# Will this change to a Trainium2 kernel pass its check?

The kernel runs 3 model parts in a row (dino, conformer, roberta) on the 8 cores of one Trainium2 chip. It is written with Tile and Bass and kept as a source tree under src/, which a build step joins into one file. The check builds it, runs it in the instruction-level simulator with the race detector on, and compares the outputs with a reference. The source before the change passes.

## The change

~~~diff
--- a/src/common/exchange.py
+++ b/src/common/exchange.py
@@ -33,8 +33,8 @@
         assert self.used == len(self.cc.sems)
         self.manager.__exit__(None, None, None)
 class Swap(Exchange):
-    def __init__(self, env, landing, entry=PAIR, more=0):
-        super().__init__(env, entry, landing, len(landing) + more)
+    def __init__(self, env, landing, sends, entry=PAIR):
+        super().__init__(env, entry, landing, sends)
     def swap(self, src, dst):
         self.send({1: (ALL, [(src, dst)])}, [dst])
 class Share(Exchange):
--- a/src/common/norms.py
+++ b/src/common/norms.py
@@ -4,20 +4,24 @@
     env.nc.vector.tensor_scalar_add(safe[:rows, :], var, eps)
     env.nc.gpsimd.tensor_tensor(out=rstd[:rows, :], in0=safe[:rows, :], in1=env.consts.minus_half[:rows, :], op=ALU.pow)
     return rstd[:rows, :]
-def statistics(env, parts, rows, eps):
-    nc, n = env.nc, len(parts)
-    st = env.stat("ln_parts", 6 * n)
-    for i, part in enumerate(parts):
-        nc.vector.bn_stats(out=st[:rows, 6 * i : 6 * i + 6], in_=part)
-    mv = env.stat("ln_mv", 2)
-    nc.vector.bn_aggr(out=mv[:rows, :], in_=st[:rows, :])
-    return mv[:rows, 0:1], rsqrt(env, mv[:rows, 1:2], eps, rows)
+class Moments:
+    def __init__(self, env, rows, parts, eps):
+        self.env, self.rows, self.eps, self.taken = env, rows, eps, 0
+        self.stats = env.stat("ln_parts", 6 * parts)
+    def take(self, part):
+        at = 6 * self.taken
+        self.env.nc.vector.bn_stats(out=self.stats[: self.rows, at : at + 6], in_=part)
+        self.taken += 1
+    def finish(self):
+        env, rows = self.env, self.rows
+        mv = env.stat("ln_mv", 2)
+        env.nc.vector.bn_aggr(out=mv[:rows, :], in_=self.stats[:rows, : 6 * self.taken])
+        return mv[:rows, 0:1], rsqrt(env, mv[:rows, 1:2], self.eps, rows)
 def normalize(env, pairs, mean, rstd, rows):
     nc = env.nc
     shift = env.stat("ln_shift", 1)
-    if len(pairs) > 1:
-        nc.vector.tensor_scalar(out=shift[:rows, :], in0=mean, scalar1=rstd, scalar2=-1.0, op0=ALU.mult, op1=ALU.mult)
-        nc.scalar.activation(out=pairs[1][0], in_=pairs[1][1], func=ACT.Identity, bias=shift[:rows, :], scale=rstd)
+    nc.vector.tensor_scalar(out=shift[:rows, :], in0=mean, scalar1=rstd, scalar2=-1.0, op0=ALU.mult, op1=ALU.mult)
+    nc.scalar.activation(out=pairs[1][0], in_=pairs[1][1], func=ACT.Identity, bias=shift[:rows, :], scale=rstd)
     out, x = pairs[0]
     nc.vector.tensor_scalar(out=out, in0=x, scalar1=mean, scalar2=rstd, op0=ALU.subtract, op1=ALU.mult)
 
--- a/src/common/sums.py
+++ b/src/common/sums.py
@@ -8,9 +8,9 @@
         self.recv = env.arena.sb(name + "_recv", [128, width], BF16, recv_at)
     def landing(self):
         return self.recv[: self.rows, :]
-    def product(self, lhsT, weights, bias, evac, per=8):
+    def product(self, lhsT, weights, bias, exchange, evac, each, per=4):
         env, nc, r = self.env, self.env.nc, self.rows
-        self.send = env.arena.sb(self.name + "_send", [128, self.width], BF16, self.send_at)
+        send = env.arena.sb(self.name + "_send", [128, self.width], BF16, self.send_at)
         self.acc = []
         for n in range(self.blocks):
             cols = slice(512 * n, 512 * n + 512)
@@ -22,10 +22,16 @@
                 last = some[-1] == len(weights) - 1
                 accumulate(nc, acc[:r, :], ((lhsT(kc), weights[kc][:, cols]) for kc in some), start=False, stop=last)
                 if last:
-                    evac(n, self.send[:r, cols], acc[:r, :])
+                    evac(n, send[:r, cols], acc[:r, :])
+                    if each:
+                        exchange.swap(send[:r, cols], self.recv[:r, cols])
+                    elif n == self.blocks - 1:
+                        exchange.swap(send[:r, :], self.recv[:r, :])
                 yield
-    def swap(self, exchange):
-        exchange.swap(self.send[: self.rows, :], self.landing())
+    def join(self, n):
+        env, r = self.env, self.rows
+        recv = self.recv[:r, 512 * n : 512 * n + 512]
+        accumulate(env.nc, self.acc[n][:r, :], [(env.consts.ident[:r, :r], recv)], start=False, more=True)
 def alternate(env, scale=None):
     def evac(n, out, psum):
         if n % 2 == 0:
--- a/src/common/weave.py
+++ b/src/common/weave.py
@@ -11,4 +11,9 @@
 def chain(*stages):
     for stage in stages:
         yield from stage
+def take(stage, count):
+    for _ in range(count):
+        if next(stage, "end") == "end":
+            return
+        yield
 
--- a/src/conformer/layer.py
+++ b/src/conformer/layer.py
@@ -1,9 +1,9 @@
-from src.common.env import BF16, F32
+from src.common.env import ACT, BF16, F32
 from src.common.exchange import Share, Swap
 from src.common.linear import accumulate
 from src.common.stream import names
 from src.common.sums import Sum, alternate, chunks_of
-from src.common.weave import chain, run, weave
+from src.common.weave import chain, run, take, weave
 from src.conformer import config as c, plan as p
 from src.conformer.attention import Attention
 from src.conformer.conv import Depthwise, Halo, diagonals, gated
@@ -27,8 +27,7 @@
         return [Sum(self.env, "c_sum", 128, c.WIDTH, p.SUMS[t], self.plan.send[t], self.plan.recv[t]) for t in range(2)]
     def rows(self, s, swap, lhsT, name, chunks, bias, scale):
         weights = chunks_of(self.env, "c_" + name, chunks, 4)
-        yield from s.product(lhsT, weights, self.bias[bias], alternate(self.env, scale), per=4)
-        s.swap(swap)
+        return s.product(lhsT, weights, self.bias[bias], swap, alternate(self.env, scale), each=True)
     def next_h(self, i):
         return self.tile("h", [128, c.CHUNKS, c.FRAMES], self.plan.h[i])
     def start(self, x_in):
@@ -37,14 +36,16 @@
     def mlp(self, name, h, settled, new, gain, bias, x_in=(None, None), cols=None):
         env = self.env
         hidden = self.tile("hid", [128, c.HIDDEN // 128, c.FRAMES], self.plan.hidden)
-        run(weave(up(self, h, hidden, name, 0), settled, (0, 5, 6, 7, 12, 13)))
+        run(weave(up(self, h, hidden, name, 0), settled, (0, 1, 3, 6, 12, 13)))
         sums = self.sums()
-        swap = Swap(env, [s.landing() for s in sums])
+        swap = Swap(env, [s.landing() for s in sums], 4)
         run(up(self, h, hidden, name, 1, last=True))
+        env.nc.scalar.preload_act_table(ACT.Exp)
         out = [self.rows(sums[t], swap, lambda kc, t=t: hidden[:, kc, 128 * t : 128 * t + 128], f"w_{name}down", c.HIDDEN // 128, f"b_{name}down", 0.5) for t in range(2)]
         run(out[0])
         steps = [settle(self, sums[t], t, 0.5, new, gain, bias, (p.FLIP_DOWN, p.FLIP_NEXT)[t], x_in[t], cols) for t in range(2)]
-        run(weave(out[1], steps[0], (0, 3, 4, 5, 6, 7)))
+        early = chain(steps[0], take(steps[1], 1))
+        run(weave(out[1], early, (0, 0, 1, 3, 6, 7)))
         swap.close()
         env.stream.done(*names(f"c_w_{name}down", 4))
         return steps[1]
@@ -55,21 +56,22 @@
         self.q = self.tile("q", [128, 2, c.HEADS, 128], plan.q)
         share = Share(env, [self.k[:], self.v[:]], 2)
         first = chain(turned(self, h, 0, "k", self.k[:, 0, 0]), self.values(h, 0))
-        run(weave(first, settled, (0, 1, 2, 3, 4, 4)))
+        run(weave(first, settled, (0, 1, 3, 3)))
         self.share(share, 0)
         run(turned(self, h, 1, "k", self.k[:, 0, 1]), self.values(h, 1))
         self.share(share, 1)
         share.close()
         env.stream.done("c_w_k0", "c_w_v0")
         sums = self.sums()
-        swap = Swap(env, [s.landing() for s in sums])
+        swap = Swap(env, [s.landing() for s in sums], 4)
         run(turned(self, h, 0, "q", self.q[:, 0]), turned(self, h, 1, "q", self.q[:, 1]))
         env.stream.done("c_w_q0")
         mix = self.tile("mix", [128, c.HEADS, c.FRAMES], plan.mix)
         run(Attention(self, mix, 0).steps())
         out = [self.rows(sums[t], swap, lambda kc, t=t: mix[:, kc, 128 * t : 128 * t + 128], "w_o", c.HEADS, "b_o", 1.0) for t in range(2)]
         side = chain(out[0], settle(self, sums[0], 0, 1.0, new, "g_c", "b_c", p.FLIP_ATTEND))
-        run(weave(chain(Attention(self, mix, 1).steps(), out[1]), side, (0, 0, 2, 4, 5, 6, 7, 8)))
+        run(weave(chain(Attention(self, mix, 1).steps(), out[1]), side, (0, 0, 2, 2, 4, 5, 8, 8)))
+        env.nc.scalar.preload_act_table(ACT.Silu)
         swap.close()
         env.stream.done("c_w_o0")
         return settle(self, sums[1], 1, 1.0, new, "g_c", "b_c", p.FLIP_NEXT)
@@ -87,13 +89,13 @@
         env, plan = self.env, self.plan
         u = self.tile("u", [128, c.GROUPS, c.FRAMES + 2 * c.REACH], plan.u)
         u2 = self.tile("u2", [128, c.GROUPS, c.FRAMES], plan.u2)
-        run(weave(gated(self, h, u, 0), settled, (0, 0, 1, 1, 2, 2)))
+        run(weave(gated(self, h, u, 0), settled, (0, 0, 0, 1, 2, 2)))
         halo = Halo(self, u)
         run(gated(self, h, u, 1))
         env.stream.done("c_w_pw10", "c_w_pw11")
         halo.send()
         tiles = [Depthwise(self, u, u2, t) for t in range(2)]
-        swap = Swap(env, [d.other[:] for d in tiles])
+        swap = Swap(env, [d.other[:] for d in tiles], 2)
         halo.place()
         for d in tiles:
             d.taps()
@@ -101,7 +103,7 @@
         swap.close()
         run(tiles[0].norm())
         sums = self.sums()
-        swap = Swap(env, [s.landing() for s in sums])
+        swap = Swap(env, [s.landing() for s in sums], 4)
         out = [self.rows(sums[t], swap, lambda kc, t=t: u2[:, kc, 128 * t : 128 * t + 128], "w_pw2", c.GROUPS, "b_pw2", 1.0) for t in range(2)]
         run(weave(out[0], tiles[1].norm(), (0, 1)))
         steps = [settle(self, sums[t], t, 1.0, new, "g_f2", "b_f2", (p.FLIP_DOWN, p.FLIP_NEXT)[t]) for t in range(2)]
--- a/src/conformer/settle.py
+++ b/src/conformer/settle.py
@@ -1,26 +1,34 @@
-from src.common.env import ALU, BF16
 from src.common.flip import flip, scaled
-from src.common.norms import normalize, statistics
+from src.common.env import ALU
+from src.common.norms import Moments, normalize
 from src.conformer import config as c
-def add_sum(layer, s, t, x_in, scale):
+def add_sum(layer, s, t, x_in, scale, moments):
     nc, x = layer.env.nc, layer.x[t]
-    for n in range(2):
-        cols = slice(512 * n, 512 * n + 512)
+    blocks = [slice(512 * n, 512 * n + 512) for n in range(2)]
+    for n, cols in enumerate(blocks):
         nc.vector.scalar_tensor_tensor(out=x[:, cols], in0=s.acc[n][:], scalar=scale, in1=x_in[:, cols], op0=ALU.mult, op1=ALU.add)
-    yield
-    nc.vector.tensor_add(x[:], x[:], s.recv[:])
-    yield
-def norm(layer, x, t, new, gain, bias, banks, cols=None):
+        yield
+    for n, cols in enumerate(blocks):
+        nc.vector.tensor_add(x[:, cols], x[:, cols], s.recv[:, cols])
+        moments.take(x[:, cols])
+        if n == 0:
+            yield
+def norm(layer, x, t, new, gain, bias, banks, cols=None, moments=None):
     env, cols = layer.env, cols or layer.cols
     parts = [x[:, 512 * n : 512 * n + 512] for n in range(2)]
-    mean, rstd = statistics(env, parts, 128, c.EPS)
-    yield
+    if moments is None:
+        moments = Moments(env, 128, 2, c.EPS)
+        for part in parts:
+            moments.take(part)
+    mean, rstd = moments.finish()
     xn = layer.tile("xn", [128, c.WIDTH], layer.plan.normed[t])
     normalize(env, [(xn[:, 512 * n : 512 * n + 512], parts[n]) for n in range(2)], mean, rstd, 128)
+    yield
     def evac(j, psum, on_act):
         scaled(env, new[:, j, 128 * t : 128 * t + 128], psum, cols.col(gain, j), cols.col(bias, j), on_act)
     yield from flip(env, xn, 128, c.CHUNKS, banks, evac)
 def settle(layer, s, t, scale, new, gain, bias, banks, x_in=None, cols=None):
-    yield from add_sum(layer, s, t, x_in or layer.x[t], scale)
-    yield from norm(layer, layer.x[t], t, new, gain, bias, banks, cols)
+    moments = Moments(layer.env, 128, 2, c.EPS)
+    yield from add_sum(layer, s, t, x_in or layer.x[t], scale, moments)
+    yield from norm(layer, layer.x[t], t, new, gain, bias, banks, cols, moments)
 
--- a/src/dino/layer.py
+++ b/src/dino/layer.py
@@ -1,14 +1,14 @@
 from concourse import bass
-from src.common.env import BF16, F32
+from src.common.env import ACT, BF16, F32
 from src.common.exchange import Share, Swap
 from src.common.stream import names
-from src.common.sums import Sum, chunks_of
-from src.common.weave import chain, run, weave
+from src.common.sums import Sum, alternate, chunks_of
+from src.common.weave import chain, run, take, weave
 from src.dino import config as c, plan as p, project
 from src.dino.attention import Attention
 from src.dino.ffn import up
 from src.dino.plan import Plan, Vectors
-from src.dino.settle import add_sum, norm, send_scaled
+from src.dino.settle import add_sum, norm, settle
 class Layer:
     def __init__(self, env):
         self.env, self.plan = env, Plan()
@@ -29,11 +29,10 @@
     def sums(self):
         plan = self.plan
         return [Sum(self.env, "d_sum", rows, c.WIDTH, p.SUMS[t], plan.send[t], plan.recv[t]) for t, (_, rows) in enumerate(c.TILES)]
-    def rows(self, s, t, swap, acts, name, chunks, bias, scale):
+    def rows(self, s, t, swap, acts, name, chunks, bias):
         first, rows = c.TILES[t]
         weights = chunks_of(self.env, "d_" + name, chunks, 3 if chunks == c.HALF_CHUNKS else 4)
-        yield from s.product(lambda kc: acts[:, kc, first : first + rows], weights, self.vectors.bias[bias], send_scaled(self, t, scale), per=4)
-        s.swap(swap)
+        return s.product(lambda kc: acts[:, kc, first : first + rows], weights, self.vectors.bias[bias], swap, alternate(self.env), each=t < 2)
     def attend(self):
         env, plan = self.env, self.plan
         self.cols = self.vectors.pack.flip()
@@ -63,37 +62,37 @@
     def project_out(self, mix):
         env, plan = self.env, self.plan
         attention = [Attention(self, mix, t) for t in range(3)]
-        run(attention[0].steps())
+        run(*(a.steps() for a in attention))
+        env.nc.scalar.preload_act_table(ACT.Silu)
         sums = self.sums()
-        swap = Swap(env, [s.landing() for s in sums])
-        out = [self.rows(sums[t], t, swap, mix, "w_o", c.HALF_CHUNKS, "b_o", "ls_a") for t in range(3)]
+        swap = Swap(env, [s.landing() for s in sums], 7)
+        out = [self.rows(sums[t], t, swap, mix, "w_o", c.HALF_CHUNKS, "b_o") for t in range(3)]
         h = self.tile("h", [128, c.CHUNKS, c.TOKENS], plan.h)
-        settle = [chain(add_sum(self, sums[t], t, self.x[t], self.x[t]), norm(self, self.x[t], t, h, "g_m", "b_m")) for t in range(3)]
+        steps = [settle(self, sums[t], t, "ls_a", h, "g_m", "b_m") for t in range(3)]
         run(out[0])
-        run(weave(chain(attention[1].steps(), attention[2].steps()), settle[0], (4, 8)))
-        run(out[1], out[2])
+        run(weave(chain(out[1], out[2]), steps[0], (2, 4, 6, 7, 11)))
         swap.close()
         env.stream.done(*names("d_w_o", 2))
-        return h, settle
-    def mlp(self, h, settle):
+        return h, steps
+    def mlp(self, h, steps):
         env, plan = self.env, self.plan
         hidden = self.tile("hid", [128, c.HIDDEN // 128, c.TOKENS], plan.hidden)
         first = chain(*(up(self, h, hidden, b, *c.SPANS[0]) for b in range(2)))
-        run(weave(first, chain(*settle[1:]), (0, 0, 1, 2, 3, 4, 5, 6, 6)))
+        run(weave(first, chain(*steps[1:]), (0, 0, 0, 1, 2, 3, 3, 3, 4, 5, 6, 6)))
         for b in range(2):
             run(up(self, h, hidden, b, *c.SPANS[1]))
             env.stream.done(f"d_w_gate{b}", f"d_w_up{b}")
         sums = self.sums()
-        swap = Swap(env, [s.landing() for s in sums])
+        swap = Swap(env, [s.landing() for s in sums], 7)
         for b in range(2, c.BLOCKS):
             run(up(self, h, hidden, b, 0, c.TOKENS))
             env.stream.done(f"d_w_gate{b}", f"d_w_up{b}")
-        out = [self.rows(sums[t], t, swap, hidden, "w_down", c.HIDDEN // 128, "b_down", "ls_m") for t in range(3)]
+        out = [self.rows(sums[t], t, swap, hidden, "w_down", c.HIDDEN // 128, "b_down") for t in range(3)]
         self.y = [self.tile(f"y{t}", [128, c.WIDTH], plan.y[t]) for t in range(3)]
-        settle = [add_sum(self, sums[t], t, self.x[t], self.y[t]) for t in range(3)]
+        ends = [add_sum(self, sums[t], t, "ls_m", self.y[t]) for t in range(3)]
         run(out[0])
-        run(weave(out[1], settle[0], (1, 4)))
-        return out[2], settle[1], settle[2], swap
+        run(weave(out[1], ends[0], (0, 2, 3)))
+        return out[2], ends[1], ends[2], swap
     def close(self, swap):
         swap.close()
         self.env.stream.done(*names("d_w_down", 4))
--- a/src/dino/settle.py
+++ b/src/dino/settle.py
@@ -1,28 +1,35 @@
 from src.common.env import ALU
 from src.common.flip import flip, scaled
-from src.common.norms import normalize, statistics
+from src.common.norms import Moments, normalize
 from src.dino import config as c, plan as p
-def send_scaled(layer, t, name):
-    rows = c.TILES[t][1]
-    def evac(n, out, psum):
-        ls = layer.vectors.scale[name][:rows, 512 * n : 512 * n + 512]
-        layer.env.nc.vector.tensor_tensor(out=out, in0=psum, in1=ls, op=ALU.mult)
-    return evac
-def add_sum(layer, s, t, x_in, out):
+def add_sum(layer, s, t, scale, out, moments=None):
     nc, rows, x = layer.env.nc, c.TILES[t][1], layer.x[t]
-    nc.gpsimd.tensor_add(x[:rows, :], x_in[:rows, :], s.send[:rows, :])
-    yield
-    nc.vector.tensor_add(out[:rows, :], x[:rows, :], s.recv[:rows, :])
-    yield
-def norm(layer, x, t, h, gain, bias):
+    for n in range(3):
+        cols, acc = slice(512 * n, 512 * n + 512), s.acc[n][:rows, :]
+        s.join(n)
+        nc.vector.tensor_tensor(out=acc, in0=acc, in1=layer.vectors.scale[scale][:rows, cols], op=ALU.mult)
+        nc.vector.tensor_add(out[:rows, cols], x[:rows, cols], acc)
+        if moments:
+            moments.take(out[:rows, cols])
+        if n < 2:
+            yield
+def norm(layer, x, t, h, gain, bias, moments=None):
     env = layer.env
     first, rows = c.TILES[t]
-    mean, rstd = statistics(env, [x[:rows, 512 * n : 512 * n + 512] for n in range(3)], rows, c.EPS)
-    yield
+    if moments is None:
+        moments = Moments(env, rows, 3, c.EPS)
+        for n in range(3):
+            moments.take(x[:rows, 512 * n : 512 * n + 512])
+    mean, rstd = moments.finish()
     xn = layer.tile("xn", [128, c.WIDTH], layer.plan.normed[t])
     cut = 896
     normalize(env, [(xn[:rows, :cut], x[:rows, :cut]), (xn[:rows, cut:], x[:rows, cut:])], mean, rstd, rows)
+    yield
     def evac(j, psum, on_act):
         scaled(env, h[:, j, first : first + rows], psum, layer.cols.col(gain, j), layer.cols.col(bias, j), on_act)
     yield from flip(env, xn, rows, c.CHUNKS, p.FLIP, evac)
+def settle(layer, s, t, scale, h, gain, bias):
+    moments = Moments(layer.env, c.TILES[t][1], 3, c.EPS)
+    yield from add_sum(layer, s, t, scale, layer.x[t], moments)
+    yield from norm(layer, layer.x[t], t, h, gain, bias, moments)
 
--- a/src/roberta/layer.py
+++ b/src/roberta/layer.py
@@ -1,4 +1,4 @@
-from src.common.env import BF16
+from src.common.env import ACT, BF16
 from src.common.exchange import Swap
 from src.common.stream import names
 from src.common.sums import Sum, alternate, chunks_of
@@ -24,12 +24,12 @@
         self.q = self.tile("q", [128, c.HALF_CHUNKS, c.TOKENS], plan.q)
         self.v = self.tile("v", [128, 2, c.HALF], plan.v)
         first = chain(keys(self, h, 0), values(self, h, 0), queries(self, h, 0))
-        run(weave(first, settled, (0, 2, 3, 4, 5, 5)))
+        run(weave(first, settled, (0, 2, 5, 5)))
         run(keys(self, h, 1), values(self, h, 1))
         if beside:
             beside()
         sums = self.sums()
-        swap = Swap(env, [s.landing() for s in sums])
+        swap = Swap(env, [s.landing() for s in sums], 4)
         env.stream.done(*names(self.key("w_k"), 1), *names(self.key("w_v"), 1))
         mix = self.tile("mix", [128, c.HALF_CHUNKS, c.TOKENS], plan.mix)
         attention = [Attention(self, mix, t) for t in range(2)]
@@ -38,22 +38,23 @@
         self.out = [self.rows(sums[t], swap, lambda kc, t=t: mix[:, kc, 128 * t : 128 * t + 128], "w_o", c.HALF_CHUNKS, "b_o") for t in range(2)]
         new = self.tile("h", [128, c.CHUNKS, c.TOKENS], plan.h[1])
         side = chain(self.out[0], settle(self, sums[0], h, new, 0, "g_a", "b_a", p.FLIP_ATTEND))
-        run(weave(chain(attention[1].steps(), self.out[1]), side, (0, 0, 2, 4, 5, 6, 7, 8)))
+        run(weave(chain(attention[1].steps(), self.out[1]), side, (0, 0, 2, 2, 4, 5, 8, 8)))
+        env.nc.scalar.preload_act_table(ACT.Gelu_apprx_tanh)
         swap.close()
         env.stream.done(*names(self.key("w_o"), 1))
         return new, settle(self, sums[1], h, new, 1, "g_a", "b_a", p.FLIP_NEXT)
     def mlp_half(self, h, settled, open_swap):
         env, plan = self.env, self.plan
         hidden = self.tile("hid", [128, c.HIDDEN // 128, c.TOKENS], plan.hidden)
-        run(weave(up(self, h, hidden, 0), settled, (0, 5, 6, 7, 12, 13)))
+        run(weave(up(self, h, hidden, 0), settled, (0, 1, 3, 6, 12, 13)))
         sums = self.sums()
         swap = open_swap([s.landing() for s in sums])
         run(up(self, h, hidden, 1, last=True))
+        env.nc.scalar.preload_act_table(ACT.Exp)
         out = [self.rows(sums[t], swap, lambda kc, t=t: hidden[:, kc, 128 * t : 128 * t + 128], "w_down", c.HIDDEN // 128, "b_down") for t in range(2)]
         run(out[0])
         return sums, swap, out[1]
     def rows(self, s, swap, lhsT, name, chunks, bias):
         weights = chunks_of(self.env, self.key(name), chunks, 4)
-        yield from s.product(lhsT, weights, self.bias[bias], alternate(self.env), per=4)
-        s.swap(swap)
+        return s.product(lhsT, weights, self.bias[bias], swap, alternate(self.env), each=True)
 
--- a/src/roberta/model.py
+++ b/src/roberta/model.py
@@ -1,7 +1,7 @@
 from src.common.env import BF16
 from src.common.exchange import Swap
 from src.common.outputs import Collect
-from src.common.weave import run, weave
+from src.common.weave import chain, run, take, weave
 from src.roberta import config as c
 from src.roberta.layer import Layer
 from src.roberta.plan import FLIP_DOWN, FLIP_NEXT, Plan, Vectors
@@ -20,13 +20,14 @@
             if not last:
                 self.next = Vectors(env, plan, i + 1)
             mid, settled = layer.attention_half(h, settled, None if i else beside)
-            sums, swap, out = layer.mlp_half(mid, settled, self.open_last if last else lambda landing: Swap(env, landing))
+            sums, swap, out = layer.mlp_half(mid, settled, self.open_last if last else lambda landing: Swap(env, landing, 4))
             if not last:
                 h = layer.tile("h", [128, c.CHUNKS, c.TOKENS], plan.h[0])
                 steps = [settle(layer, sums[t], mid, h, t, "g_m", "b_m", (FLIP_DOWN, FLIP_NEXT)[t]) for t in range(2)]
             else:
                 steps = [finish(layer, sums[t], mid, t, self.store) for t in range(2)]
-            run(weave(out, steps[0], (0, 3, 4, 5, 6, 7)))
+            early = chain(steps[0], take(steps[1], 1))
+            run(weave(out, early, (0, 0, 1, 3, 6, 7)))
             if not last:
                 swap.close()
             env.stream.done(*(layer.key("w_down") + str(j) for j in range(4)))
@@ -36,7 +37,7 @@
     def open_last(self, landing):
         env, out = self.env, self.env.outs[2]
         land = env.arena.sb("r_land", [128, 3, 2, c.WIDTH], BF16, self.plan.landing)
-        swap = Swap(env, [*landing, land[:]], entry=None, more=1)
+        swap = Swap(env, [*landing, land[:]], 6, entry=None)
         self.collect = Collect(env, swap, lambda p, t: land[:, p - 1, t, :], lambda p, t: out[256 * p + 128 * t : 256 * p + 128 * t + 128, :])
         return swap
     def store(self, t, y):
--- a/src/roberta/settle.py
+++ b/src/roberta/settle.py
@@ -1,38 +1,36 @@
-from src.common.env import ALU, BF16
+from src.common.env import ALU
 from src.common.flip import flip, scaled
 from src.common.linear import accumulate
-from src.common.norms import normalize, statistics
+from src.common.norms import Moments, normalize
 from src.roberta import config as c
-def complete(layer, s, h, t):
-    env, nc = layer.env, layer.env.nc
-    ident, tokens = env.consts.ident[:], slice(128 * t, 128 * t + 128)
-    for j in range(c.CHUNKS):
-        accumulate(nc, s.acc[j // 4][:, 128 * (j % 4) : 128 * (j % 4) + 128], [(h[:, j, tokens], ident)], start=False, stop=False, more=True)
-    yield
+def normed(layer, s, h, t):
+    env, tokens = layer.env, slice(128 * t, 128 * t + 128)
+    ident, moments = env.consts.ident[:], Moments(env, 128, 2, c.EPS)
     for n in range(2):
-        accumulate(nc, s.acc[n][:], [(ident, s.recv[:, 512 * n : 512 * n + 512])], start=False, stop=True, more=True)
+        for j in range(4):
+            out = s.acc[n][:, 128 * j : 128 * j + 128]
+            accumulate(env.nc, out, [(h[:, 4 * n + j, tokens], ident)], start=False, stop=False, more=True)
+        yield
+    for n in range(2):
+        s.join(n)
+        moments.take(s.acc[n][:])
+        if n == 0:
+            yield
+    mean, rstd = moments.finish()
+    xn = layer.tile("xn", [128, c.WIDTH], layer.plan.normed[t])
+    normalize(env, [(xn[:, 512 * n : 512 * n + 512], s.acc[n][:]) for n in range(2)], mean, rstd, 128)
+    layer.xn = xn
     yield
 def settle(layer, s, h, new, t, gain, bias, banks):
-    env = layer.env
-    yield from complete(layer, s, h, t)
-    mean, rstd = statistics(env, [a[:] for a in s.acc], 128, c.EPS)
-    yield
-    xn = layer.tile("xn", [128, c.WIDTH], layer.plan.normed[t])
-    normalize(env, [(xn[:, 512 * n : 512 * n + 512], s.acc[n][:]) for n in range(2)], mean, rstd, 128)
+    yield from normed(layer, s, h, t)
     def evac(j, psum, on_act):
-        scaled(env, new[:, j, 128 * t : 128 * t + 128], psum, layer.cols.col(gain, j), layer.cols.col(bias, j), on_act)
-    yield from flip(env, xn, 128, c.CHUNKS, banks, evac)
+        scaled(layer.env, new[:, j, 128 * t : 128 * t + 128], psum, layer.cols.col(gain, j), layer.cols.col(bias, j), on_act)
+    yield from flip(layer.env, layer.xn, 128, c.CHUNKS, banks, evac)
 def finish(layer, s, h, t, store):
-    env, nc = layer.env, layer.env.nc
-    yield from complete(layer, s, h, t)
-    mean, rstd = statistics(env, [a[:] for a in s.acc], 128, c.EPS)
-    yield
-    xn = layer.tile("xn", [128, c.WIDTH], layer.plan.normed[t])
-    normalize(env, [(xn[:, 512 * n : 512 * n + 512], s.acc[n][:]) for n in range(2)], mean, rstd, 128)
-    yield
+    nc, last = layer.env.nc, layer.vectors.last
+    yield from normed(layer, s, h, t)
     y = layer.tile(f"y{t}", [128, c.WIDTH], layer.plan.y[t])
-    last = layer.vectors.last
-    nc.vector.tensor_tensor(out=y[:], in0=xn[:], in1=last["g_m"][:], op=ALU.mult)
+    nc.vector.tensor_tensor(out=y[:], in0=layer.xn[:], in1=last["g_m"][:], op=ALU.mult)
     nc.vector.tensor_tensor(out=y[:], in0=y[:], in1=last["b_m"][:], op=ALU.add)
     store(t, y)
     yield
--- a/src/schedule.py
+++ b/src/schedule.py
@@ -15,13 +15,13 @@
     env.stream = Stream(env, layout.RING.start, layout.RING.size)
     env.stream.add(dino_plan.loads(env.ins) + conformer_plan.loads(env) + roberta_plan.loads(env.ins))
     env.stream.pump()
-    h, settle = dino.project_out(dino.attend())
+    h, steps = dino.project_out(dino.attend())
     conformer = Conformer(env)
-    last, *settle, swap = dino.mlp(h, settle)
+    last, *ends, swap = dino.mlp(h, steps)
     conformer.settle_vectors()
-    run(weave(last, settle[0], (3, 6)))
+    run(weave(last, ends[0], (0, 2, 3)))
     dino.close(swap)
-    run(settle[1])
+    run(ends[1])
     first_output(env, dino.y)
     first = conformer.start(dino.y)
     run(first[0])
~~~

## Review

The change rewrites exchange counts, Sum.product, settle weaves and PSUM accumulations. How does Sum in src/common/sums.py lay out its banks, blocks and accumulators, which join now rewrites?

~~~text
$ cat -n src/common/sums.py | sed -n '1,60p'
1	from src.common.env import BF16, F32
2	from src.common.linear import accumulate
3	class Sum:
4	    def __init__(self, env, name, rows, width, banks, send_at, recv_at):
5	        self.env, self.name, self.rows, self.width, self.banks = env, name, rows, width, banks
6	        self.blocks = width // 512
7	        self.send_at = send_at
8	        self.recv = env.arena.sb(name + "_recv", [128, width], BF16, recv_at)
9	    def landing(self):
10	        return self.recv[: self.rows, :]
11	    def product(self, lhsT, weights, bias, evac, per=8):
12	        env, nc, r = self.env, self.env.nc, self.rows
13	        self.send = env.arena.sb(self.name + "_send", [128, self.width], BF16, self.send_at)
14	        self.acc = []
15	        for n in range(self.blocks):
16	            cols = slice(512 * n, 512 * n + 512)
17	            acc = env.arena.ps(self.name + "_acc", [128, 512], F32, self.banks[n])
18	            self.acc.append(acc)
19	            nc.tensor.matmul(acc[:r, :], lhsT=env.consts.once[0:1, :r], rhs=bias[0:1, cols], start=True, stop=False)
20	            for k in range(0, len(weights), per):
21	                some = range(k, min(k + per, len(weights)))
22	                last = some[-1] == len(weights) - 1
23	                accumulate(nc, acc[:r, :], ((lhsT(kc), weights[kc][:, cols]) for kc in some), start=False, stop=last)
24	                if last:
25	                    evac(n, self.send[:r, cols], acc[:r, :])
26	                yield
27	    def swap(self, exchange):
28	        exchange.swap(self.send[: self.rows, :], self.landing())
29	def alternate(env, scale=None):
30	    def evac(n, out, psum):
31	        if n % 2 == 0:
32	            env.nc.scalar.mul(out, psum, 1.0 if scale is None else scale)
33	        elif scale is None:
34	            env.nc.vector.tensor_copy(out, psum)
35	        else:
36	            env.nc.vector.tensor_scalar_mul(out, psum, scale)
37	    return evac
38	def chunks_of(env, key, count, per):
39	    out = []
40	    for i in range(count // per):
41	        w = env.stream.get(f"{key}{i}")
42	        out += [w[:, j, :] for j in range(per)]
43	    return out
~~~

sums.py places each acc at the banks given by the plan. Which banks do the dino sums, the flips and the attention hold, and where do send, recv and y lie?

~~~text
$ cat -n src/dino/plan.py | sed -n '1,55p'
1	from src.common import layout
2	from src.common.stream import Load, row_blocks
3	from src.common.vectors import Pack, bias_row, broadcast
4	from src.dino import config as c
5	SUMS = ((0, 1, 2), (3, 4, 5), (0, 1, 2))
6	TURN = (0, 1, 2, 3, 4, 5)
7	SCORES = (0, 3)
8	PFLIP, MIX = 6, 7
9	FLIP = (6, 7)
10	class Plan:
11	    def __init__(self):
12	        main, keys, values = layout.MAIN.again(), layout.KEYS.again(), layout.VALUES.again()
13	        small, spare, row = layout.SMALL.again(), layout.SPARE.again(), 2 * c.WIDTH
14	        self.x = main.several(3, 2 * row)
15	        self.h = main.take(2 * c.CHUNKS * c.TOKENS)
16	        self.scale = {n: main.take(row) for n in ("ls_a", "ls_m")}
17	        self.bias = {n: main.take(row) for n in ("b_o", "b_down")}
18	        self.send, self.recv = main.several(3, row), main.several(3, row)
19	        self.x_in = self.recv
20	        self.k, self.v = keys.take(2 * c.HALF_CHUNKS * c.KEYS), values.take(2 * c.KEY_CHUNKS * c.HALF)
21	        self.q, self.mix = small.several(2, 2 * c.HALF_CHUNKS * c.TOKENS)
22	        self.p, self.extra = small.several(3, 2 * c.KEYS), small.several(c.HEADS // 4, 2 * c.KEYS)
23	        self.flipped = spare.several(3, 2 * c.KEYS)
24	        self.pack_rows, self.cols = spare.take(256), spare.take(512)
25	        self.normed = [spare.take(row), self.flipped[0]]
26	        self.normed.append(self.normed[0])
27	        self.hidden = self.k
28	        values = values.again()
29	        self.y, self.gate = values.several(3, row), values.several(2, 4 * c.TOKENS)
30	def loads(ins):
31	    w = {k[5:]: v for k, v in ins.items() if k.startswith("dino_w_")}
32	    out = []
33	    for name in ("w_k", "w_v", "w_q"):
34	        out += row_blocks("d_" + name, w[name], c.WIDTH, 6)
35	    out += row_blocks("d_w_o", w["w_o"], c.HALF, 3)
36	    for i in range(c.BLOCKS):
37	        for name in ("w_gate", "w_up"):
38	            cols = slice(c.BLOCK * i, c.BLOCK * i + c.BLOCK)
39	            out.append(Load(f"d_{name}{i}", w[name][:, cols].rearrange("(c p) n -> p c n", p=128), (128, c.CHUNKS, c.BLOCK)))
40	    out += row_blocks("d_w_down", w["w_down"], c.HIDDEN, 4)
41	    return out
42	class Vectors:
43	    def __init__(self, env, plan):
44	        ins = {k[5:]: v for k, v in env.ins.items() if k.startswith("dino_")}
45	        names = ("g_a", "b_a", "b_q", "b_k", "b_v", "g_m", "b_m", "b_gate", "b_up")
46	        self.pack = Pack(env, "d_cols", [(n, ins[n][:]) for n in names], plan.pack_rows, plan.cols, FLIP[1], env.nc.scalar)
47	    def later(self, env, plan):
48	        ins = {k[5:]: v for k, v in env.ins.items() if k.startswith("dino_")}
49	        self.scale = {n: broadcast(env, "d_" + n, ins[n][:], at) for n, at in plan.scale.items()}
50	        self.bias = {n: bias_row(env, "d_" + n, ins[n][:], at) for n, at in plan.bias.items()}
~~~

The dino plan gives the sums of t=0 and t=2 the same banks 0 to 2, so on each of these banks the join of t=0 has to be compared with the opening of t=2's acc. How does weave place the side steps?

~~~text
$ cat -n src/common/weave.py | sed -n '1,13p'
1	def run(*stages):
2	    for stage in stages:
3	        for _ in stage:
4	            pass
5	def weave(main, side, at):
6	    for i, _ in enumerate(main):
7	        for _ in range(list(at).count(i)):
8	            next(side, None)
9	        yield
10	    yield from side
11	def chain(*stages):
12	    for stage in stages:
13	        yield from stage
~~~

Weave runs a side step after the main step of its index. In what order do attention, products, settles and exchanges run in src/dino/layer.py, and which tiles do they use?

~~~text
$ cat -n src/dino/layer.py | sed -n '1,80p'
1	from concourse import bass
2	from src.common.env import BF16, F32
3	from src.common.exchange import Share, Swap
4	from src.common.stream import names
5	from src.common.sums import Sum, chunks_of
6	from src.common.weave import chain, run, weave
7	from src.dino import config as c, plan as p, project
8	from src.dino.attention import Attention
9	from src.dino.ffn import up
10	from src.dino.plan import Plan, Vectors
11	from src.dino.settle import add_sum, norm, send_scaled
12	class Layer:
13	    def __init__(self, env):
14	        self.env, self.plan = env, Plan()
15	        self.load_x()
16	        self.vectors = Vectors(env, self.plan)
17	    def tile(self, name, shape, at, dtype=BF16):
18	        return self.env.arena.sb("d_" + name, shape, dtype, at)
19	    def load_x(self):
20	        env = self.env
21	        pair, x = env.rank // 2, env.ins["dino_x"]
22	        first = (pair * c.MAIN, pair * c.MAIN + 128, pair * c.EXTRA + 4 * c.MAIN)
23	        self.x_in = []
24	        for i, (_, rows) in enumerate(c.TILES):
25	            t = self.tile(f"xin{i}", [128, c.WIDTH], self.plan.x_in[i])
26	            env.nc.sync.dma_start(out=t[:rows, :], in_=x[bass.ds(first[i], rows), :])
27	            self.x_in.append(t)
28	        self.x = [self.tile(f"x{i}", [128, c.WIDTH], at, F32) for i, at in enumerate(self.plan.x)]
29	    def sums(self):
30	        plan = self.plan
31	        return [Sum(self.env, "d_sum", rows, c.WIDTH, p.SUMS[t], plan.send[t], plan.recv[t]) for t, (_, rows) in enumerate(c.TILES)]
32	    def rows(self, s, t, swap, acts, name, chunks, bias, scale):
33	        first, rows = c.TILES[t]
34	        weights = chunks_of(self.env, "d_" + name, chunks, 3 if chunks == c.HALF_CHUNKS else 4)
35	        yield from s.product(lambda kc: acts[:, kc, first : first + rows], weights, self.vectors.bias[bias], send_scaled(self, t, scale), per=4)
36	        s.swap(swap)
37	    def attend(self):
38	        env, plan = self.env, self.plan
39	        self.cols = self.vectors.pack.flip()
40	        h = self.tile("h", [128, c.CHUNKS, c.TOKENS], plan.h)
41	        self.k = self.tile("k", [128, c.KEYS * c.HALF_CHUNKS], plan.k)
42	        self.v = self.tile("v", [128, c.KEY_CHUNKS, c.HALF], plan.v)
43	        self.q = self.tile("q", [128, c.HALF_CHUNKS, c.TOKENS], plan.q)
44	        share = Share(env, [self.k[:], self.v[:]], 2)
45	        start = [norm(self, self.x_in[t], t, h, "g_a", "b_a") for t in range(3)]
46	        run(start[0])
47	        run(weave(project.keys(self, h, 0), chain(*start[1:]), (0, 1, 2, 3, 3, 4, 4, 5, 5)))
48	        self.vectors.later(env, plan)
49	        for t in range(3):
50	            rows = c.TILES[t][1]
51	            env.nc.gpsimd.tensor_copy(self.x[t][:rows, :], self.x_in[t][:rows, :])
52	        run(project.keys(self, h, 1))
53	        main, extra = c.key_views(self.k)
54	        flat = lambda ap: ap.rearrange("p c n -> p (c n)")
55	        share.share([lambda s: flat(main[:, s]), lambda s: flat(extra[:, s])], [self.k[:]])
56	        run(*(project.values(self, h, t) for t in range(3)))
57	        share.share([lambda s: flat(self.v[:, 2 * s : 2 * s + 2, :]), lambda s: self.v[s * c.EXTRA : (s + 1) * c.EXTRA, 8, :]], [self.v[:]])
58	        share.close()
59	        env.stream.done(*names("d_w_k", 2), *names("d_w_v", 2))
60	        run(project.queries(self, h, 0), project.queries(self, h, 1))
61	        env.stream.done(*names("d_w_q", 2))
62	        return self.tile("mix", [128, c.HALF_CHUNKS, c.TOKENS], plan.mix)
63	    def project_out(self, mix):
64	        env, plan = self.env, self.plan
65	        attention = [Attention(self, mix, t) for t in range(3)]
66	        run(attention[0].steps())
67	        sums = self.sums()
68	        swap = Swap(env, [s.landing() for s in sums])
69	        out = [self.rows(sums[t], t, swap, mix, "w_o", c.HALF_CHUNKS, "b_o", "ls_a") for t in range(3)]
70	        h = self.tile("h", [128, c.CHUNKS, c.TOKENS], plan.h)
71	        settle = [chain(add_sum(self, sums[t], t, self.x[t], self.x[t]), norm(self, self.x[t], t, h, "g_m", "b_m")) for t in range(3)]
72	        run(out[0])
73	        run(weave(chain(attention[1].steps(), attention[2].steps()), settle[0], (4, 8)))
74	        run(out[1], out[2])
75	        swap.close()
76	        env.stream.done(*names("d_w_o", 2))
77	        return h, settle
78	    def mlp(self, h, settle):
79	        env, plan = self.env, self.plan
80	        hidden = self.tile("hid", [128, c.HIDDEN // 128, c.TOKENS], plan.hidden)
~~~

The placement rule behind the tiles is also open: how does the arena place a new tile on the same bytes or bank as an older one?

~~~text
$ cat -n src/common/arena.py | sed -n '1,26p'
1	BANK = 2048
2	class Arena:
3	    def __init__(self, sbuf, psum):
4	        self.sbuf, self.psum, self.turn = sbuf, psum, {}
5	    def sb(self, name, shape, dtype, at):
6	        return self.sbuf.tile(list(shape), dtype, name=name, offset=at)
7	    def ps(self, name, shape, dtype, bank):
8	        return self.psum.tile(list(shape), dtype, name=name, offset=bank * BANK)
9	    def next(self, places):
10	        i = self.turn.get(tuple(places), 0)
11	        self.turn[tuple(places)] = i + 1
12	        return places[i % len(places)]
13	class Ring:
14	    def __init__(self, start, size):
15	        self.start, self.size, self.head, self.held = start, size, 0, {}
16	    def take(self, key, nbytes):
17	        nbytes = -(-nbytes // 32) * 32
18	        assert nbytes <= self.size
19	        at = self.head if self.head + nbytes <= self.size else 0
20	        if any(lo < at + nbytes and at < hi for lo, hi in self.held.values()):
21	            return None
22	        self.held[key] = (at, at + nbytes)
23	        self.head = at + nbytes
24	        return self.start + at
25	    def give(self, key):
26	        del self.held[key]
~~~

Dino t=0 joins at indices 2, 4 and 6, while out[2] opens banks 0, 1 and 2 at indices 6, 8 and 10. Which banks does dino's up use beside the joins of t=1 and t=2?

~~~text
$ cat -n src/dino/ffn.py | sed -n '1,16p'
1	from src.common.env import ACT, ALU, F32
2	from src.common.linear import accumulate
3	from src.dino import config as c, plan as p
4	def up(layer, h, hidden, block, first, n):
5	    env, nc = layer.env, layer.env.nc
6	    for j in range(c.BLOCK // 128):
7	        m, ps = c.BLOCK // 128 * block + j, []
8	        for name in ("w_gate", "w_up"):
9	            w = env.stream.get(f"d_{name}{block}")
10	            one = env.arena.ps("d_" + name, [128, n], F32, env.arena.next(p.TURN))
11	            accumulate(nc, one[:], ((w[:, kc, 128 * j : 128 * j + 128], h[:, kc, first : first + n]) for kc in range(c.CHUNKS)))
12	            ps.append(one)
13	        gate = env.arena.sb("d_gate", [128, n], F32, env.arena.next(tuple(layer.plan.gate)))
14	        nc.scalar.activation(out=gate[:], in_=ps[0][:], func=ACT.Silu, bias=layer.cols.col("b_gate", m))
15	        nc.vector.scalar_tensor_tensor(out=hidden[:, m, first : first + n], in0=ps[1][:], scalar=layer.cols.col("b_up", m), in1=gate[:], op0=ALU.add, op1=ALU.mult)
16	        yield
~~~

The pools and env.stat decide rotation of the ln_parts statistics. How many buffers does env.stat give a name?

~~~text
$ cat -n src/common/env.py | sed -n '1,26p'
1	from contextlib import ExitStack, contextmanager
2	from concourse import mybir
3	from src.common.arena import Arena
4	BF16, F32 = mybir.dt.bfloat16, mybir.dt.float32
5	ACT = mybir.ActivationFunctionType
6	ALU = mybir.AluOpType
7	AX = mybir.AxisListType
8	ENGINE = mybir.EngineType
9	ORDERED = {ENGINE.PE, ENGINE.Activation, ENGINE.DVE, ENGINE.Pool, ENGINE.SP}
10	class Env:
11	    def __init__(self, tc, ins, outs, arena, small):
12	        self.tc, self.nc, self.ins, self.outs = tc, tc.nc, ins, outs
13	        self.arena, self.small = arena, small
14	        self.rank = tc.nc.sync.partition_id()
15	        self.consts = None
16	        self.stream = None
17	    @classmethod
18	    @contextmanager
19	    def open(cls, tc, ins, outs):
20	        with ExitStack() as stack:
21	            arena = Arena(stack.enter_context(tc.sbuf_pool(name="arena", bufs=1)), stack.enter_context(tc.psum_pool(name="banks", bufs=1)))
22	            small = stack.enter_context(tc.sbuf_pool(name="small", bufs=4))
23	            stack.enter_context(tc.manual_schedule(engines=ORDERED))
24	            yield cls(tc, ins, outs, arena, small)
25	    def stat(self, name, cols, dtype=F32):
26	        return self.small.tile([128, cols], dtype, name=name)
~~~

Open hazard: acc of t=1 and t=2 (banks 3-5, 0-2) against up's turn over banks 0-5, with two tiles in each main step. Which lines in the Tile pages of the docs say what happens to an older tile whose bytes a newer tile with an offset takes?

~~~text
$ grep -rnE 'offset=N|offset=|manual_schedule' docs
(library or docs, not printed)
~~~

The grep pointed to 02-tile.md, lines 48 to 65 and 184, for offset tiles and manual order. What exactly is the wait of a first write, and what follows for a later use of the older tile?

~~~text
$ cat -n docs/trainium-docs/programming-models/02-tile.md | sed -n '46,68p'
(library or docs, not printed)
~~~

The manual order page is needed too. What does the page say of a wait that the written order of an engine cannot satisfy?

~~~text
$ cat -n docs/trainium-docs/programming-models/02-tile.md | sed -n '182,212p'
(library or docs, not printed)
~~~

By 02-tile.md, the first write of a tile placed with offset= waits for the last use of tiles written earlier on its bytes. In a manual_schedule region, the compile ends in a deadlock when an instruction of an ordered engine waits for a slot that nothing but a later-written instruction of that engine frees. How many TURN tiles does project.py take, so where does the turn stand when up begins?

~~~text
$ cat -n src/dino/project.py | sed -n '1,37p'
1	from src.common.env import ACT, F32
2	from src.common.linear import accumulate
3	from src.dino import config as c, plan as p
4	def flipped(layer, h, span, key, bias, outs):
5	    env, nc = layer.env, layer.env.nc
6	    w = [env.stream.get(f"{key}{i}") for i in range(2)]
7	    first, n = c.SPANS[span]
8	    for m in range(c.HALF_CHUNKS):
9	        ps = env.arena.ps("d_proj", [128, n], F32, env.arena.next(p.TURN))
10	        accumulate(nc, ps[:], ((w[kc // 6][:, kc % 6, 128 * m : 128 * m + 128], h[:, kc, first : first + n]) for kc in range(c.CHUNKS)))
11	        for i, (view, at, size) in enumerate(outs):
12	            if (m + i) % 2:
13	                nc.scalar.activation(out=view[:, m, :], in_=ps[:, at - first : at - first + size], func=ACT.Identity, bias=layer.cols.col(bias, m))
14	            else:
15	                nc.vector.tensor_scalar_add(view[:, m, :], ps[:, at - first : at - first + size], layer.cols.col(bias, m))
16	        yield
17	def keys(layer, h, span):
18	    main, extra = c.key_views(layer.k)
19	    outs = [(main[:, 0, :, :128], 0, 128)] if span == 0 else [(main[:, 0, :, 128:], 128, 128), (extra[:, 0], c.MAIN, c.EXTRA)]
20	    return flipped(layer, h, span, "d_w_k", "b_k", outs)
21	def queries(layer, h, span):
22	    first, n = c.SPANS[span]
23	    return flipped(layer, h, span, "d_w_q", "b_q", [(layer.q[:, :, first : first + n], first, n)])
24	def values(layer, h, t):
25	    env, nc = layer.env, layer.env.nc
26	    w = [env.stream.get(f"d_w_v{i}") for i in range(2)]
27	    first, rows = c.TILES[t]
28	    for half in range(2):
29	        cols = slice(384 * half, 384 * half + 384)
30	        ps = env.arena.ps("d_val", [128, 384], F32, env.arena.next(p.TURN))
31	        accumulate(nc, ps[:rows, :], ((h[:, kc, first : first + rows], w[kc // 6][:, kc % 6, cols]) for kc in range(c.CHUNKS)))
32	        out = layer.v[:rows, t if t < 2 else 8, cols]
33	        if half:
34	            nc.scalar.copy(out, ps[:rows, :])
35	        else:
36	            nc.vector.tensor_copy(out, ps[:rows, :])
37	        yield
~~~

The turn is at 0: 12 keys, 6 values, 12 queries. The old dino settle decides whether t=1 and t=2 read acc at all beside up. What did add_sum and norm read, and how many steps did they take?

~~~text
$ cat -n src/dino/settle.py | sed -n '1,27p'
1	from src.common.env import ALU
2	from src.common.flip import flip, scaled
3	from src.common.norms import normalize, statistics
4	from src.dino import config as c, plan as p
5	def send_scaled(layer, t, name):
6	    rows = c.TILES[t][1]
7	    def evac(n, out, psum):
8	        ls = layer.vectors.scale[name][:rows, 512 * n : 512 * n + 512]
9	        layer.env.nc.vector.tensor_tensor(out=out, in0=psum, in1=ls, op=ALU.mult)
10	    return evac
11	def add_sum(layer, s, t, x_in, out):
12	    nc, rows, x = layer.env.nc, c.TILES[t][1], layer.x[t]
13	    nc.gpsimd.tensor_add(x[:rows, :], x_in[:rows, :], s.send[:rows, :])
14	    yield
15	    nc.vector.tensor_add(out[:rows, :], x[:rows, :], s.recv[:rows, :])
16	    yield
17	def norm(layer, x, t, h, gain, bias):
18	    env = layer.env
19	    first, rows = c.TILES[t]
20	    mean, rstd = statistics(env, [x[:rows, 512 * n : 512 * n + 512] for n in range(3)], rows, c.EPS)
21	    yield
22	    xn = layer.tile("xn", [128, c.WIDTH], layer.plan.normed[t])
23	    cut = 896
24	    normalize(env, [(xn[:rows, :cut], x[:rows, :cut]), (xn[:rows, cut:], x[:rows, cut:])], mean, rstd, rows)
25	    def evac(j, psum, on_act):
26	        scaled(env, h[:, j, first : first + rows], psum, layer.cols.col(gain, j), layer.cols.col(bias, j), on_act)
27	    yield from flip(env, xn, rows, c.CHUNKS, p.FLIP, evac)
~~~

Open and unread: conformer and Roberta plans and banks. Does the build stop on the dino bank order?

## Verdict

1. The change moves dino's partner sum into PSUM: join(n) is a PE matmul into s.acc[n], then DVE reads it. Before, src/dino/settle.py lines 11-15 read only send, recv and x, so the acc banks were free after the evacuation.
2. SUMS gives t=1 banks 3-5 and t=2 banks 0-2; up (src/dino/ffn.py line 10) takes two tiles a step from TURN, banks 0-5. The turn is at 0: 12 + 6 + 12 = 30 tiles in project.py, 30 mod 6 = 0.
3. project_out is safe: joins of t=0 follow indices 2, 4, 6; out[2] opens banks 0-2 at 6, 8, 10, and weave runs main first.
4. In mlp, t=1 joins follow index 0 (up took banks 0, 1), and the t=2 joins come after them in the chain. up's matmul of index 0 already needs bank 0, whose older acc has its join(0) written later on PE.
5. 02-tile.md: the first write of a tile placed with offset=, as in arena.py, waits for the last use of tiles written earlier on its bytes; env.py orders PE as written. PE waits on its own later instruction: a cycle, found by the build.
6. Conformer and Roberta banks, unread, stay open; they weigh less than step 4.

Forecast: deadlock.

## The check

~~~text
tile_stack_dino_conformer_roberta.py: 40 modules, 1565 lines
E   concourse.bass_interp.DeadlockException: Deadlock detected!
E   Tile d_w_gate_3319 (needed by I-3320, InstMatmult from src/common/linear.py:4) is waiting for a slot of tag 'offset=0 bytes=2048 bufs=1 align_bytes=32' of pool 'banks' (bufs=1); all of that tag's slots are held by d_sum_acc_3053.
E   Tile w_d_w_up3_3767 (needed by I-3768, InstDMACopy from src/common/stream.py:25) is waiting for a slot of tag 'offset=73728 bytes=12288 bufs=1 align_bytes=32' of pool 'arena' (bufs=1); all of that tag's slots are held by w_d_w_gate0_188.
E   If the tiles on a line above must be live at the same time, raise bufs= for their tag or give some of them another tag.
E   If tiles on the same bytes must be live at the same time, give one of them other bytes, for example with offset= or a larger ring window.
Core 0 deadlocked waiting for tile slot d_w_gate_3319 (space=PSUM, bytes=262144, tag=Some("offset=0 bytes=2048 bufs=1 align_bytes=32_banks_98")) in I-3320
Core 0 deadlocked waiting for tile slot w_d_w_up3_3767 (space=SB, bytes=1572864, tag=Some("offset=73728 bytes=12288 bufs=1 align_bytes=32_arena_95")) in I-3768
(cores stuck: [0]; every core's waits and its program are in check.log)
1 failed
~~~

## Finding the cause

The output names d_w_gate at offset 0 waiting for d_sum_acc, as the verdict had it. The 12 KB stream tile waits on w_gate0, still used by later up steps. Conformer's bank plan is still open: which banks do its sums, flips and turn take, given dino accs now live longer?

~~~text
$ cat -n src/conformer/plan.py | sed -n '1,64p'
1	from concourse import bass
2	from src.common import layout
3	from src.common.stream import Load, col_blocks, row_blocks
4	from src.common.vectors import Pack, bias_row
5	from src.conformer import config as c
6	SUMS = ((0, 1), (2, 3))
7	TURN = (4, 5, 6)
8	SCORES = (4, 6)
9	PFLIP, MIX = 2, 3
10	FLIP = 7
11	FLIP_ATTEND, FLIP_DOWN, FLIP_NEXT = (0, 1), (6, 7), (0, 7)
12	FLIP_CONV = ((6, 7), (6, 7))
13	class Plan:
14	    def __init__(self):
15	        main, keys, values = layout.MAIN.again(), layout.KEYS.again(), layout.VALUES.again()
16	        small, spare, row = layout.SMALL.again(), layout.SPARE.again(), 2 * c.WIDTH
17	        self.x = main.several(2, 2 * row)
18	        self.h = main.several(2, 2 * c.CHUNKS * c.FRAMES)
19	        self.hidden = main.take(2 * c.HIDDEN // 128 * c.FRAMES)
20	        self.send, self.recv, self.normed = main.several(2, row), main.several(2, row), main.several(2, row)
21	        self.q, self.mix = main.several(2, 2 * c.HEADS * c.FRAMES)
22	        self.raw = main.several(2, 2 * c.HALF)
23	        self.straight, self.crossed = main.several(2, 2 * c.HALF)
24	        self.flipped, self.p = main.several(2, 2 * c.KEYS), main.several(3, 2 * c.KEYS)
25	        self.k, self.v = keys.take(2 * c.HEADS * c.KEYS), values.take(2 * c.KEYS // 128 * c.HALF)
26	        self.bias = {n: small.take(row) for n in BIASES}
27	        self.cos, self.sin = small.several(2, 2 * c.FRAMES)
28	        self.swap, self.half_bias = small.take(256), small.take(32)
29	        self.pack_rows, self.cols = small.several(2, 256), small.several(2, 512)
30	        self.turn_rows = small.several(2, 512)
31	        self.diag = spare.take(2 * c.TAPS * c.GROUPS * 128)
32	        keys = keys.again()
33	        self.u = keys.take(2 * c.GROUPS * (c.FRAMES + 2 * c.REACH))
34	        self.edge, self.edges = keys.take(2 * c.GROUPS * 2 * c.REACH), keys.take(2 * 2 * c.GROUPS * 2 * c.REACH)
35	        self.gate, self.u2 = keys.several(2, 4 * c.HALF), keys.take(2 * c.GROUPS * c.FRAMES)
36	        self.half_stats, self.other_stats = keys.several(2, 32), keys.several(2, 32)
37	BIASES = ("b_f1down", "b_o", "b_pw2", "b_f2down")
38	def loads(env):
39	    w = {k[10:]: v for k, v in env.ins.items() if k.startswith("conformer_w_")}
40	    half = env.rank % 2
41	    out = col_blocks("c_w_f1up", w["w_f1up"], c.WIDTH, c.HIDDEN, 512)
42	    out += row_blocks("c_w_f1down", w["w_f1down"], c.HIDDEN, 4)
43	    for name in ("w_k", "w_v", "w_q"):
44	        out += col_blocks("c_" + name, w[name], c.WIDTH, c.HALF, 512)
45	    out += row_blocks("c_w_o", w["w_o"], c.HALF, 4)
46	    for i in range(2):
47	        view = w["w_pw1"][:, bass.ds(half * c.CHANNELS + i * c.WIDTH, c.CHANNELS)].rearrange("(c p) n -> p c n", p=128)
48	        out.append(Load(f"c_w_pw1{i}", view, (128, c.CHUNKS, c.CHANNELS)))
49	    out += row_blocks("c_w_pw2", w["w_pw2"], c.CHANNELS, 4)
50	    out += col_blocks("c_w_f2up", w["w_f2up"], c.WIDTH, c.HIDDEN, 512)
51	    out += row_blocks("c_w_f2down", w["w_f2down"], c.HIDDEN, 4)
52	    return out
53	class Vectors:
54	    def __init__(self, env, plan):
55	        ins = {k[10:]: v for k, v in env.ins.items() if k.startswith("conformer_")}
56	        half = env.rank % 2
57	        names = ("g_f1", "b_f1", "b_f1up", "g_a", "b_a", "b_q", "b_k", "b_v", "g_c", "b_c", "g_dw", "b_dw", "g_f2", "b_f2", "b_f2up")
58	        items = [(n, ins[n][:]) for n in names]
59	        for i, name in enumerate(("b_pw1u", "b_pw1g")):
60	            items.append((name, ins["b_pw1"][bass.ds(half * c.CHANNELS + i * c.WIDTH, c.CHANNELS)]))
61	        self.pack = Pack(env, "c_cols", items, plan.pack_rows[0], plan.cols[0], FLIP)
62	        rest = [(f"tap{j}", ins["taps"][j, :]) for j in range(c.TAPS)] + [(n, ins[n][:]) for n in ("g_out", "b_out")]
63	        self.rest = Pack(env, "c_rest", rest, plan.pack_rows[1], plan.cols[1], FLIP)
64	        self.bias = {n: bias_row(env, "c_" + n, ins[n][:], at) for n, at in plan.bias.items()}
~~~

Roberta's side steps moved to index 8 with FLIP_ATTEND on banks 2 and 3. How many steps does Roberta's attention yield before out[1] opens those banks?

~~~text
$ cat -n src/roberta/attention.py | sed -n '1,55p'
1	from src.common.env import ALU, BF16, F32
2	from src.common.linear import accumulate
3	from src.common.softmax import Softmax
4	from src.roberta import config as c, plan as p
5	def heads(j):
6	    first = 4 * (j // 2) + j % 2
7	    return first, first + 2
8	class Attention:
9	    def __init__(self, layer, mix, t):
10	        self.layer, self.env, self.nc, self.mix, self.t = layer, layer.env, layer.env.nc, mix, t
11	        self.p, self.flips, self.av = {}, {}, None
12	    def steps(self):
13	        for j in range(7):
14	            if 0 <= j - 2 < 4:
15	                self.flip(j - 2)
16	            if j < 4:
17	                self.scores(j)
18	            if 0 <= j - 1 < 4:
19	                self.p[j - 1].level()
20	            if j in (4, 6):
21	                self.average(j - 4)
22	                self.average(j - 3)
23	            yield
24	        tokens = slice(128 * self.t, 128 * self.t + 128)
25	        self.nc.vector.tensor_tensor(out=self.mix[:, :, tokens], in0=self.av[:], in1=self.layer.cols.over("b_v", c.HALF_CHUNKS, 128), op=ALU.add)
26	        yield
27	    def scores(self, j):
28	        layer, env, nc, t = self.layer, self.env, self.nc, self.t
29	        s = env.arena.ps("r_s", [128, 2, c.TOKENS], F32, env.arena.next(p.SCORES))
30	        for i, head in enumerate(heads(j)):
31	            dims, chunk = slice(64 * (head % 2), 64 * (head % 2) + 64), head // 2
32	            nc.tensor.matmul(s[:, i, :], lhsT=layer.q[dims, chunk, 128 * t : 128 * t + 128], rhs=layer.k[dims, chunk, :], start=True, stop=True)
33	        probs = layer.tile("p", [128, 2, c.TOKENS], layer.plan.p[j])
34	        self.p[j] = Softmax(env, probs[:], s[:], c.SCALE)
35	    def flip(self, j):
36	        env, nc = self.env, self.nc
37	        if j % 2 == 0:
38	            self.bank = env.arena.ps("r_flip", [128, 8, 128], BF16, p.PFLIP)
39	        for i in range(2):
40	            for kc in range(2):
41	                nc.tensor.transpose(self.bank[:, 4 * (j % 2) + 2 * i + kc, :], self.p[j].out[:, i, 128 * kc : 128 * kc + 128], env.consts.ident[:])
42	        if j % 2:
43	            pt = env.arena.sb("r_pt", [128, 8, 128], BF16, self.layer.plan.flipped[j // 2])
44	            if j == 1:
45	                nc.vector.tensor_copy(pt[:], self.bank[:])
46	            else:
47	                nc.scalar.copy(pt[:], self.bank[:])
48	            self.flips[j - 1], self.flips[j] = pt[:, :4, :], pt[:, 4:, :]
49	    def average(self, j):
50	        env, nc, v = self.env, self.nc, self.layer.v
51	        if self.av is None:
52	            self.av = env.arena.ps("r_av", [128, c.HALF_CHUNKS, 128], F32, p.MIX)
53	        for i, head in enumerate(heads(j)):
54	            out = self.av[64 * (head % 2) : 64 * (head % 2) + 64, head // 2, :]
55	            accumulate(nc, out, ((v[:, kc, 64 * head : 64 * head + 64], self.flips[j][:, 2 * i + kc, :]) for kc in range(2)))
~~~

The same count is open in conformer. How many steps does its attention yield before its out[1] opens the second pair of banks?

~~~text
$ cat -n src/conformer/attention.py | sed -n '1,46p'
1	from src.common.env import ALU, BF16, F32
2	from src.common.linear import accumulate
3	from src.common.softmax import Softmax
4	from src.conformer import config as c, plan as p
5	class Attention:
6	    def __init__(self, layer, mix, t):
7	        self.layer, self.env, self.nc, self.mix, self.t = layer, layer.env, layer.env.nc, mix, t
8	        self.probs, self.flipped, self.av = {}, {}, None
9	    def steps(self):
10	        for i in range(c.HEADS + 3):
11	            if 0 <= i - 2 < c.HEADS:
12	                self.flip(i - 2)
13	            if i < c.HEADS:
14	                self.scores(i)
15	            if 0 <= i - 1 < c.HEADS:
16	                self.probs[i - 1].level()
17	            if 0 <= i - 3 < c.HEADS:
18	                self.average(i - 3)
19	            yield
20	        tokens = slice(128 * self.t, 128 * self.t + 128)
21	        self.nc.vector.tensor_tensor(out=self.mix[:, :, tokens], in0=self.av[:], in1=self.layer.cols.over("b_v", c.HEADS, 128), op=ALU.add)
22	        yield
23	    def scores(self, head):
24	        layer, env, nc = self.layer, self.env, self.nc
25	        s = env.arena.ps("c_s", [128, c.KEYS], F32, env.arena.next(p.SCORES))
26	        keys = layer.k[:].rearrange("p s t m n -> p (s t) m n")
27	        for b in range(2):
28	            nc.tensor.matmul(s[:, 512 * b : 512 * b + 512], lhsT=layer.q[:, self.t, head, :], rhs=keys[:, 4 * b : 4 * b + 4, head, :], start=True, stop=True)
29	        probs = layer.tile("p", [128, 1, c.KEYS], layer.plan.p[head % 3])
30	        self.probs[head] = Softmax(env, probs[:], s[:].unsqueeze(1), c.SCALE)
31	    def flip(self, head):
32	        env, nc = self.env, self.nc
33	        ps = env.arena.ps("c_flip", [128, 8, 128], BF16, p.PFLIP)
34	        for i in range(8):
35	            nc.tensor.transpose(ps[:, i, :], self.probs[head].out[:, 0, 128 * i : 128 * i + 128], env.consts.ident[:])
36	        pt = self.layer.tile("pt", [128, 8, 128], self.layer.plan.flipped[head % 2])
37	        if head % 2:
38	            nc.scalar.copy(pt[:], ps[:])
39	        else:
40	            nc.vector.tensor_copy(pt[:], ps[:])
41	        self.flipped[head] = pt
42	    def average(self, head):
43	        if self.av is None:
44	            self.av = self.env.arena.ps("c_av", [128, c.HEADS, 128], F32, p.MIX)
45	        v, pt = self.layer.v, self.flipped[head]
46	        accumulate(self.nc, self.av[:, head, :], ((v[:, kc, 128 * head : 128 * head + 128], pt[:, kc, :]) for kc in range(8)))
~~~

How does src/dino/layer.py stand from project_out to the end after the change?

~~~text
$ cat -n src/dino/layer.py | sed -n '62,98p'
62	    def project_out(self, mix):
63	        env, plan = self.env, self.plan
64	        attention = [Attention(self, mix, t) for t in range(3)]
65	        run(*(a.steps() for a in attention))
66	        env.nc.scalar.preload_act_table(ACT.Silu)
67	        sums = self.sums()
68	        swap = Swap(env, [s.landing() for s in sums], 7)
69	        out = [self.rows(sums[t], t, swap, mix, "w_o", c.HALF_CHUNKS, "b_o") for t in range(3)]
70	        h = self.tile("h", [128, c.CHUNKS, c.TOKENS], plan.h)
71	        steps = [settle(self, sums[t], t, "ls_a", h, "g_m", "b_m") for t in range(3)]
72	        run(out[0])
73	        run(weave(chain(out[1], out[2]), steps[0], (2, 4, 6, 7, 11)))
74	        swap.close()
75	        env.stream.done(*names("d_w_o", 2))
76	        return h, steps
77	    def mlp(self, h, steps):
78	        env, plan = self.env, self.plan
79	        hidden = self.tile("hid", [128, c.HIDDEN // 128, c.TOKENS], plan.hidden)
80	        first = chain(*(up(self, h, hidden, b, *c.SPANS[0]) for b in range(2)))
81	        run(weave(first, chain(*steps[1:]), (0, 0, 0, 1, 2, 3, 3, 3, 4, 5, 6, 6)))
82	        for b in range(2):
83	            run(up(self, h, hidden, b, *c.SPANS[1]))
84	            env.stream.done(f"d_w_gate{b}", f"d_w_up{b}")
85	        sums = self.sums()
86	        swap = Swap(env, [s.landing() for s in sums], 7)
87	        for b in range(2, c.BLOCKS):
88	            run(up(self, h, hidden, b, 0, c.TOKENS))
89	            env.stream.done(f"d_w_gate{b}", f"d_w_up{b}")
90	        out = [self.rows(sums[t], t, swap, hidden, "w_down", c.HIDDEN // 128, "b_down") for t in range(3)]
91	        self.y = [self.tile(f"y{t}", [128, c.WIDTH], plan.y[t]) for t in range(3)]
92	        ends = [add_sum(self, sums[t], t, "ls_m", self.y[t]) for t in range(3)]
93	        run(out[0])
94	        run(weave(out[1], ends[0], (0, 2, 3)))
95	        return out[2], ends[1], ends[2], swap
96	    def close(self, swap):
97	        swap.close()
98	        self.env.stream.done(*names("d_w_down", 4))
~~~

The vectors that conformer settles between dino's products need a bank too. Which callers in src/conformer take a PSUM tile by name, and at which bank?

~~~text
$ grep -rnE 'arena\.ps\(|Pack\(|HEADS =|HEADS,|HIDDEN|def steps|bank = |def settle_vectors|vectors\.|\.flip\(\)' src/conformer
src/conformer/turn.py:25:            ps = env.arena.ps("c_turn", [128, 2, 128], BF16, p.FLIP)
src/conformer/turn.py:34:    shape = [128, c.HEADS, 128]
src/conformer/turn.py:35:    ps = env.arena.ps("c_proj", shape, F32, env.arena.next(p.TURN))
src/conformer/turn.py:42:    nc.vector.tensor_tensor(out=raw[:], in0=ps[:], in1=layer.cols.over("b_" + name, c.HEADS, 128), op=ALU.add)
src/conformer/turn.py:44:    other = env.arena.ps("c_other", shape, F32, env.arena.next(p.TURN))
src/conformer/config.py:4:HEADS, HEAD = 4, 128
src/conformer/config.py:6:HIDDEN = 2048
src/conformer/layer.py:19:        self.bias = self.vectors.bias
src/conformer/layer.py:22:    def settle_vectors(self):
src/conformer/layer.py:23:        self.cols, self.rest = self.vectors.pack.flip(), self.vectors.rest.flip()
src/conformer/layer.py:38:        hidden = self.tile("hid", [128, c.HIDDEN // 128, c.FRAMES], self.plan.hidden)
src/conformer/layer.py:44:        out = [self.rows(sums[t], swap, lambda kc, t=t: hidden[:, kc, 128 * t : 128 * t + 128], f"w_{name}down", c.HIDDEN // 128, f"b_{name}down", 0.5) for t in range(2)]
src/conformer/layer.py:54:        self.k = self.tile("k", [128, 4, 2, c.HEADS, 128], plan.k)
src/conformer/layer.py:56:        self.q = self.tile("q", [128, 2, c.HEADS, 128], plan.q)
src/conformer/layer.py:69:        mix = self.tile("mix", [128, c.HEADS, c.FRAMES], plan.mix)
src/conformer/layer.py:71:        out = [self.rows(sums[t], swap, lambda kc, t=t: mix[:, kc, 128 * t : 128 * t + 128], "w_o", c.HEADS, "b_o", 1.0) for t in range(2)]
src/conformer/layer.py:84:        ps = env.arena.ps("c_val", [128, c.HALF], F32, env.arena.next(p.TURN))
src/conformer/mlp.py:7:    for m in range(c.HIDDEN // 128):
src/conformer/mlp.py:9:        ps = env.arena.ps("c_up", [128, 128], F32, env.arena.next(p.TURN))
src/conformer/project.py:11:    hidden = env.arena.sb("c_hid", [128, c.HIDDEN // 128, c.FRAMES], BF16, layer.plan.hidden)
src/conformer/project.py:12:    for m in range(c.HIDDEN // 128):
src/conformer/project.py:16:    add_half(layer, lambda kc, cols: hidden[:, kc, cols], c.HIDDEN // 128, f"c_w_{name}down", 0.5)
src/conformer/project.py:19:    ps = env.arena.ps("c_proj", [128, c.FRAMES], F32, env.arena.next_bank(BANKS))
src/conformer/project.py:38:            ps = env.arena.ps("c_turn", [128, 128], BF16, 7)
src/conformer/project.py:50:    k = env.arena.sb("c_k", [128, 4, c.HEADS, c.FRAMES], BF16, plan.k)
src/conformer/project.py:52:    q = env.arena.sb("c_q", [128, c.HEADS, c.FRAMES], BF16, plan.q)
src/conformer/project.py:57:        ps = env.arena.ps("c_val", [128, c.HALF], F32, env.arena.next_bank(BANKS))
src/conformer/project.py:71:        other = env.arena.ps("c_other", [128, c.FRAMES], F32, env.arena.next_bank(BANKS))
src/conformer/plan.py:19:        self.hidden = main.take(2 * c.HIDDEN // 128 * c.FRAMES)
src/conformer/plan.py:41:    out = col_blocks("c_w_f1up", w["w_f1up"], c.WIDTH, c.HIDDEN, 512)
src/conformer/plan.py:42:    out += row_blocks("c_w_f1down", w["w_f1down"], c.HIDDEN, 4)
src/conformer/plan.py:50:    out += col_blocks("c_w_f2up", w["w_f2up"], c.WIDTH, c.HIDDEN, 512)
src/conformer/plan.py:51:    out += row_blocks("c_w_f2down", w["w_f2down"], c.HIDDEN, 4)
src/conformer/plan.py:61:        self.pack = Pack(env, "c_cols", items, plan.pack_rows[0], plan.cols[0], FLIP)
src/conformer/plan.py:63:        self.rest = Pack(env, "c_rest", rest, plan.pack_rows[1], plan.cols[1], FLIP)
src/conformer/conv.py:22:        one = env.arena.ps("c_gated", shape, F32, env.arena.next(p.TURN))
src/conformer/conv.py:63:        self.ps = env.arena.ps("c_conv", [128, c.CHANNELS], F32, p.TURN[t])
src/conformer/attention.py:9:    def steps(self):
src/conformer/attention.py:21:        self.nc.vector.tensor_tensor(out=self.mix[:, :, tokens], in0=self.av[:], in1=self.layer.cols.over("b_v", c.HEADS, 128), op=ALU.add)
src/conformer/attention.py:25:        s = env.arena.ps("c_s", [128, c.KEYS], F32, env.arena.next(p.SCORES))
(42 lines in all)
~~~

Conformer is clear: FLIP_ATTEND there is banks 0 and 1. Roberta is not: seven loop yields plus one make eight, so index 8 is out[1] on bank 2, and its flip at index 8 wants the same bank. Does one patch for both pending-join cycles build and run?

The message names d_w_gate at offset 0, held by d_sum_acc. The change makes add_sum in src/dino/settle.py call s.join, so the t=2 accs in banks 0-2 stay live until side steps 6 to 8 of the weave at src/dino/layer.py line 81, after index 3. The up of index 0 already writes bank 0 through TURN; PE runs in written order, and the join stands behind that matmul. The same cycle stands in src/roberta/layer.py: the changed list (0, 0, 2, 2, 4, 5, 8, 8) puts the FLIP_ATTEND transposes (banks 2, 3) after index 8, where out[1] opens bank 2 for an acc whose join comes later. Its old list had them at 6, before out[1].

~~~diff
--- a/src/dino/ffn.py
+++ b/src/dino/ffn.py
@@ -1,13 +1,13 @@
 from src.common.env import ACT, ALU, F32
 from src.common.linear import accumulate
 from src.dino import config as c, plan as p
-def up(layer, h, hidden, block, first, n):
+def up(layer, h, hidden, block, first, n, banks=p.TURN):
     env, nc = layer.env, layer.env.nc
     for j in range(c.BLOCK // 128):
         m, ps = c.BLOCK // 128 * block + j, []
         for name in ("w_gate", "w_up"):
             w = env.stream.get(f"d_{name}{block}")
-            one = env.arena.ps("d_" + name, [128, n], F32, env.arena.next(p.TURN))
+            one = env.arena.ps("d_" + name, [128, n], F32, env.arena.next(banks))
             accumulate(nc, one[:], ((w[:, kc, 128 * j : 128 * j + 128], h[:, kc, first : first + n]) for kc in range(c.CHUNKS)))
             ps.append(one)
         gate = env.arena.sb("d_gate", [128, n], F32, env.arena.next(tuple(layer.plan.gate)))
--- a/src/dino/layer.py
+++ b/src/dino/layer.py
@@ -77,8 +77,9 @@
     def mlp(self, h, steps):
         env, plan = self.env, self.plan
         hidden = self.tile("hid", [128, c.HIDDEN // 128, c.TOKENS], plan.hidden)
-        first = chain(*(up(self, h, hidden, b, *c.SPANS[0]) for b in range(2)))
-        run(weave(first, chain(*steps[1:]), (0, 0, 0, 1, 2, 3, 3, 3, 4, 5, 6, 6)))
+        run(take(steps[1], 3))
+        first = chain(*(up(self, h, hidden, b, *c.SPANS[0], (p.SUMS[1], p.TURN)[b]) for b in range(2)))
+        run(weave(first, chain(*steps[1:]), (1, 2, 3, 3, 3, 4, 5, 6, 6)))
         for b in range(2):
             run(up(self, h, hidden, b, *c.SPANS[1]))
             env.stream.done(f"d_w_gate{b}", f"d_w_up{b}")
--- a/src/roberta/layer.py
+++ b/src/roberta/layer.py
@@ -38,7 +38,7 @@
         self.out = [self.rows(sums[t], swap, lambda kc, t=t: mix[:, kc, 128 * t : 128 * t + 128], "w_o", c.HALF_CHUNKS, "b_o") for t in range(2)]
         new = self.tile("h", [128, c.CHUNKS, c.TOKENS], plan.h[1])
         side = chain(self.out[0], settle(self, sums[0], h, new, 0, "g_a", "b_a", p.FLIP_ATTEND))
-        run(weave(chain(attention[1].steps(), self.out[1]), side, (0, 0, 2, 2, 4, 5, 8, 8)))
+        run(weave(chain(attention[1].steps(), self.out[1]), side, (0, 0, 2, 2, 4, 5, 7, 7)))
         env.nc.scalar.preload_act_table(ACT.Gelu_apprx_tanh)
         swap.close()
         env.stream.done(*names(self.key("w_o"), 1))
~~~

The build likely passes: the first four up steps use banks 3 to 5, whose joins are written before them, and the t=2 joins precede any up tile on banks 0 to 2. The Roberta flip precedes out[1]. The run likely matches the reference; a further bank cycle in unread lines is the remaining risk.

~~~text
tile_stack_dino_conformer_roberta.py: 40 modules, 1566 lines
Relative error of output 0 in the simulator: 3.222e-03
Relative error of output 1 in the simulator: 5.144e-03
Relative error of output 2 in the simulator: 5.468e-03
1 passed
~~~

The fix was run again with one part left out at a time (lines of the changed kernel):
- src/dino/ffn.py:4: needed; without it: E   TypeError: dino_ffn__up() takes 6 positional arguments but 7 were given
- src/dino/ffn.py:10: needed; without it: E   concourse.bass_interp.DeadlockException: Deadlock detected!
- src/dino/layer.py:80: needed; without it: E   concourse.bass_interp.DeadlockException: Deadlock detected!
- src/roberta/layer.py:41: needed; without it: E   concourse.bass_interp.DeadlockException: Deadlock detected!

## Why

The build stops in Tile's scheduler: d_w_gate, in bank 0, waits for d_sum_acc. The change adds s.join in src/dino/settle.py, a PE matmul into the acc. The t=2 joins stood after index 3 of the weave, up's matmul into bank 0 at index 0, and env.py keeps PE in written order. With the dino and Roberta edits the check passed; leaving out ffn.py:10, dino/layer.py:80 or roberta/layer.py:41 gave a deadlock. Those reruns print no tile names and Roberta's plan is not printed, so its cycle between the flip's transposes and out[1]'s acc is an inference. On dino's bank 0, and by that inference in Roberta, the build failed where a tile's first PE write stood between another tile's first write and last PE use on the same bank, and held where it did not.

Read before the verdict: src/common/sums.py:1-60, src/dino/plan.py:1-55, src/common/weave.py:1-13, src/dino/layer.py:1-80, src/common/arena.py:1-26, src/dino/ffn.py:1-16, src/common/env.py:1-26, docs/trainium-docs/programming-models/02-tile.md:46-68, docs/trainium-docs/programming-models/02-tile.md:182-212, src/dino/project.py:1-37, src/dino/settle.py:1-27.
